# Will this change to a Trainium2 kernel pass its check?

The kernel runs 3 model parts in a row (ast, owsm, falcon3) on the 8 cores of one Trainium2 chip. It is written with Tile and Bass and kept as a source tree under src/, which a build step joins into one file. The check builds it, runs it in the instruction-level simulator with the race detector on, and compares the outputs with a reference. The source before the change passes.

## The change

~~~diff
--- a/src/ast/first.py
+++ b/src/ast/first.py
@@ -8,9 +8,10 @@
 ALU, ACT = mybir.AluOpType, mybir.ActivationFunctionType
 GROUPS = ((0, 1), (2, 3), (4,))
 CORES = ((0, 3), (3, 6), (6, 8))
-BANKS = ((1, 5), (6, 7), (6, 7))
+BANKS = ((6, 7), (1, 5), (6, 7))
+ON_DVE = (2, 1, 1)
 BLOCKS = ((192, 0, 0, 2), (320, 128, 4, 3))
-ROOT, SHIFT = 10, 15
+ROOT = 10
 def load(s):
     x, marks = s.ins["ast_x"][:, :].rearrange("(i p) f -> p i f", p=P), []
     for lo, hi in ((0, 1), (1, 3), (3, 5)):
@@ -35,13 +36,9 @@
         act.wait(act.step(nc.scalar.activation(self.col(ROOT + i), self.col(2 * i + 1), ACT.Ln, bias=self.col(norm.EPS))))
         self.root[i] = act.step(nc.scalar.activation(self.col(ROOT + i), self.col(ROOT + i), ACT.Exp, scale=-0.5))
     def centre(self, i):
-        s, nc, v, act, out, x = self.s, self.nc, self.s.dve, self.s.act, self.s.a["xhats"][:, i], self.s.a["xall"][:, i]
+        s, v = self.s, self.s.dve
         v.wait(self.root[i])
-        if i % 4 == 0:
-            self.centred[i] = v.step(nc.vector.tensor_scalar(out, x, self.col(2 * i), self.col(ROOT + i), ALU.subtract, ALU.mult))
-        else:
-            act.wait(v.step(nc.vector.tensor_scalar(self.col(SHIFT + i), self.col(2 * i), self.col(ROOT + i), -1.0, ALU.mult, ALU.mult)))
-            self.centred[i] = act.step(nc.scalar.activation(out, x, ACT.Identity, bias=self.col(SHIFT + i), scale=self.col(ROOT + i)))
+        self.centred[i] = v.step(self.nc.vector.tensor_scalar(s.a["xhats"][:, i], s.a["xall"][:, i], self.col(2 * i), self.col(ROOT + i), ALU.subtract, ALU.mult))
     def place(self, g, k):
         n = 128 * len(GROUPS[g])
         return BANKS[g][k // 3], self.s.a.bank_bf(BANKS[g][k // 3], 1024)[:, n * (k % 3):n * (k % 3) + n]
@@ -57,7 +54,7 @@
         s, nc, t = self.s, self.nc, 128 * GROUPS[g][0]
         for k in range(KT):
             (b, ps), gain, bias = self.place(g, k), s.cols[0].col("a0g_a", k), s.cols[0].col("a0b_a", k)
-            line, out = (s.act, s.dve)[k // 3], s.a["hallk"][:, k, t:t + 128 * len(GROUPS[g])]
+            line, out = s.dve if k // 3 >= ON_DVE[g] else s.act, s.a["hallk"][:, k, t:t + 128 * len(GROUPS[g])]
             line.wait(self.turned[g], s.cols[0].ready)
             if line is s.dve:
                 self.ready[g, k] = line.step(nc.vector.tensor_scalar(out, ps, gain, bias, ALU.mult, ALU.add))
@@ -79,29 +76,32 @@
         return pe.step(mm)
 def run(s, landed, meanwhile):
     f = First(s, landed)
+    x = s.a["xall"][:, 0]
     s.pe.wait(landed[0])
-    warm.keep(s, 0, 6, s.a["xall"][:, 0])
-    for i in (0, 1):
-        f.stats(i)
-    s.cols[0].turn(s.ident, BIAS_BANK)
-    for i in (0, 1):
-        f.centre(i)
-        f.turn(0, i)
+    warm.keep(s, 0, 6, x)
+    f.stats(0)
+    f.stats(1)
+    s.cols[0].turn(s.ident, 1)
+    f.centre(0)
+    f.turn(0, 0)
+    warm.keep(s, 0, 3, x)
     f.stats(2)
+    f.centre(1)
+    f.turn(0, 1)
+    warm.keep(s, 0, 2, x)
     f.gains(0)
+    biases, row = project.biases(s, 0)
     f.stats(3)
-    for i in (2, 3):
-        f.centre(i)
+    f.centre(2)
+    f.turn(1, 0)
     f.keys_and_queries(0)
-    for j in (0, 1):
-        f.turn(1, j)
     f.stats(4)
+    f.centre(3)
+    f.turn(1, 1)
     f.gains(1)
     f.centre(4)
-    biases, row = project.biases(s, 0)
-    f.keys_and_queries(1, range(3))
     f.turn(2, 0)
-    f.keys_and_queries(1, range(3, KT))
+    f.keys_and_queries(1)
     f.gains(2)
     meanwhile()
     marks = []
--- a/src/ast/project.py
+++ b/src/ast/project.py
@@ -8,8 +8,8 @@
 COLUMNS = {QA: ("q", 0), QB: ("q", 128), KA: ("k", 0), KB: ("k", 128)}
 PART = {"q": 0, "k": 192, "v": 384}
 def biases(s, l):
-    _, columns = fold.bias_columns(s, BIAS_BANK, 0, [(f"a{l}b_{n}", lo, [], []) for n, lo in COLUMNS.values()], [s.qrows.ready()])
-    return columns, fold.value_row(s, BIAS_BANK, f"a{l}b_v", 192, [], [])[1]
+    _, columns = fold.bias_columns(s, 1, 0, [(f"a{l}b_{n}", lo, [], []) for n, lo in COLUMNS.values()], [s.qrows.ready()])
+    return columns, fold.value_row(s, 1, f"a{l}b_v", 192, [], [])[1]
 def prepare(s, l):
     w = s.stream.get(f"a{l}qkv", s.pe, s.dve)
     norm_bias = [s.cols[0].col16(f"a{l}b_a", k) for k in range(KT)]
--- a/src/common/arena.py
+++ b/src/common/arena.py
@@ -30,7 +30,7 @@
 OVER = [
     plan([("raw", [P, 2, P], F32)], FIXED["hidt"][0]), plan([("u32", [P, 1024], F32)], FIXED["hidt"][0]), plan([("biased", [P, 2, 640], F32)], FIXED["hidt"][0]),
     plan([("mixn", [P, 672], BF)], FIXED["send"][0]), plan([("toeplitz", [P, 2, 1152], BF)], OWSM["pair"][0]), plan([("hankel", [P, 2, 1152], BF)], OWSM["mtaps"][0] + 7680),
-    plan([("stage", [P, 3, P], BF)], OWSM["gated"][0]), plan([("xall", [P, 5, 768], BF)], OWSM["taps"][0]), plan([("xhats", [P, 5, 768], BF)], OWSM["mtaps"][0]),
+    plan([("stage", [P, 3, P], BF)], OWSM["gated"][0]), plan([("xall", [P, 5, 768], BF)], OWSM["pair"][0]), plan([("xhats", [P, 5, 768], BF)], ATTEND["v"][0]),
     plan([("fall", [P, C, 8 * T], BF), ("fh", [P, 16, 96], BF), ("fsilu", [P, 2, 384], F32), ("fhid", [P, 8, 96], BF)], ATTEND["hallk"][0]),
     plan([("fpart", [P, 2048], BF), ("fgot", [P, C, 256], BF), ("fres", [P, 256], BF), ("ffin", [P, 256], BF), ("fout", [P, C, 256], BF)], OWSM["taps"][0]),
 ]
--- a/src/common/setup.py
+++ b/src/common/setup.py
@@ -17,24 +17,27 @@
     ones = s.dve.step(nc.vector.memset(a["raw"][:, 0, :], 1.0))
     zeroed = consts.fill(s, s.dve, "qrows")
     s.ident = consts.identity(s, ones)
-    zeroed = [zeroed] + [consts.fill(s, s.dve, n) for n in ("rows", "qt", "kt", "vrow")]
+    for part in (a["qt"][0:64, 0, 320:640], a["qt"][64:128, 0, 0:320], a["qt"][64:128, 1, 0:320], a["kt"][64:128, 1, :], a["vrow"][:]):
+        s.dve.step(nc.vector.memset(part, 0.0))
     s.core(s.pe)
     s.pe.wait(s.ident)
     s.cols = [Columns(s, s.act, 0, ast_plan.columns(ins), ast_plan.BIAS16)]
-    s.stream.allow("a0qkv")
-    s.qrows = Rows(s, "qrows", s.sp, ast_plan.projection_rows(ins) + owsm_plan.projection_rows(ins), zeroed[0])
-    s.rows = Rows(s, "rows", s.sp, ast_plan.rows(ins) + owsm_plan.rows(ins), zeroed[1])
-    s.stream.allow(ast_config.LOADS[0][0])
+    s.qrows = Rows(s, "qrows", s.sp, ast_plan.projection_rows(ins), zeroed)
+    s.stream.allow("a0oB")
+    s.own = Loads(s.tc, "own")
+    s.own.start(nc.sync.dma_start(out=a["y_bf"][0:T, 0:768], in_=ins["ast_x"][bass.ds(s.core(s.sp) * T, T), :]))
     return landed
 def rest(s):
     nc, a, ins = s.nc, s.a, s.ins
-    x = Loads(s.tc, "own")
-    x.start(nc.sync.dma_start(out=a["y_bf"][0:T, 0:768], in_=ins["ast_x"][bass.ds(s.core(s.sp) * T, T), :]))
-    s.pool.wait(x.all())
-    s.own = s.pool.step(nc.gpsimd.tensor_copy(a["x"][0:T, 0:768], a["y_bf"][0:T, 0:768]))
-    s.free.give("y_bf", s.own)
+    zeroed = consts.fill(s, s.dve, "rows")
     consts.fill(s, s.pool, "send")
     s.flip = consts.flip(s)
     s.core(s.pool)
+    s.pool.wait(s.own.all())
+    s.own = s.pool.step(nc.gpsimd.tensor_copy(a["x"][0:T, 0:768], a["y_bf"][0:T, 0:768]))
+    s.free.give("y_bf", s.own)
+    s.rows = Rows(s, "rows", s.sp, ast_plan.rows(ins) + owsm_plan.rows(ins), zeroed)
+    s.qrows.more(s.sp, owsm_plan.projection_rows(ins))
+    s.stream.allow(ast_config.LOADS[0][0])
     s.cols += [Columns(s, s.sp, 1, owsm_plan.columns(ins) + owsm_plan.taps(ins), owsm_plan.BIAS16, 16), Columns(s, s.sp, 2, owsm_plan.merge_taps(ins) + falcon_plan.columns(ins))]
 
--- a/src/common/vectors.py
+++ b/src/common/vectors.py
@@ -2,16 +2,20 @@
 from src.common.order import Loads
 class Rows:
     def __init__(self, s, tile, line, table, zeroed):
-        self.s, self.name, self.where, self.loads = s, tile, {}, Loads(s.tc, tile)
+        self.s, self.name, self.where, self.loads = s, tile, {}, []
         line.wait(zeroed)
+        self.more(line, table)
+    def more(self, line, table):
+        loads = Loads(self.s.tc, f"{self.name}{len(self.loads)}")
+        self.loads.append(loads)
         for r, names, n, src, at in table:
             for i, name in enumerate(names):
                 self.where[name] = (r + i * n, at)
-            self.loads.start(line.eng.dma_start(out=self.tile()[r:r + n * len(names), at:at + src.shape[-1]], in_=src))
+            loads.start(line.eng.dma_start(out=self.tile()[r:r + n * len(names), at:at + src.shape[-1]], in_=src))
     def tile(self):
         return self.s.a[self.name]
     def ready(self):
-        return self.loads.all()
+        return self.loads[-1].all()
     def row(self, name, lo, n):
         at = self.where[name][1] + lo % 1024
         assert at + n <= self.tile().shape[-1]
--- a/src/owsm/project.py
+++ b/src/owsm/project.py
@@ -7,7 +7,7 @@
 def prepare(s):
     nc, v, w = s.nc, s.dve, s.stream.get("oqkv", s.pe, s.dve)
     norm_bias = [s.cols[1].col16("b_a", k) for k in range(KT)]
-    _, biases = fold.bias_columns(s, BIAS_BANK, 0, [(f"b_{n}", 0, [w[:, i, k, :] for k in range(KT)], norm_bias) for i, n in enumerate("qk")], [])
+    _, biases = fold.bias_columns(s, BIAS_BANK, 0, [(f"b_{n}", 0, [w[:, i, k, :] for k in range(KT)], norm_bias) for i, n in enumerate("qk")], [s.qrows.ready()])
     used, row = fold.value_row(s, BIAS_BANK, "b_v", 128, [w[:, V, k, :] for k in range(KT)], norm_bias)
     s.pe.wait(row)
     by_tile = w[:].rearrange("p n k f -> p k n f")
~~~

## Review

The diff moves xall onto the offset of pair and xhats onto the offset of v in src/common/arena.py. Which tiles lie at those offsets, how large are they, and which other tiles does the printed plan put on the same bytes?

~~~text
$ cat -n src/common/arena.py | sed -n '1,75p'
1	from concourse import mybir
2	BF, F32 = mybir.dt.bfloat16, mybir.dt.float32
3	BASE, END = 16512, 229344
4	P, T, C = 128, 80, 8
5	def size(shape, dtype):
6	    n = 1
7	    for d in shape[1:]:
8	        n *= d
9	    return -(-n * (2 if dtype == BF else 4) // 32) * 32
10	def plan(entries, at):
11	    out = {}
12	    for name, shape, dtype in entries:
13	        out[name] = (at, shape, dtype)
14	        at += size(shape, dtype)
15	    return out, at
16	FIXED, AT = plan([
17	    ("ident", [P, P], BF), ("flip", [P, P], BF), ("cols", [P, 384], F32), ("cols16", [P, 32], BF), ("rows", [P, 1024], BF), ("qrows", [P, 640], BF),
18	    ("stats", [P, 64], F32), ("small", [P, 64], F32), ("roots", [P, 16], BF), ("rootb", [P, 2, 320], BF), ("biases", [P, 16], F32), ("x", [P, 1024], F32), ("y_bf", [P, 1024], BF),
19	    ("xhat", [P, 1024], BF), ("xmine", [P, 8 * T], BF), ("hmine", [P, 8, T], BF), ("yt", [P, 8, T], BF), ("hall", [P, C, 6 * T], BF), ("send", [P, 672], BF),
20	    ("recv", [P, C * 84], BF), ("vrow", [P, 192], BF), ("hidt", [P, 24, T], BF), ("spare", [P, 640], BF),
21	], BASE)
22	ATTEND, ATTEND_END = plan([
23	    ("hallk", [P, 6, C * T], BF), ("qt", [P, 2, 640], BF), ("kt", [P, 2, 640], BF), ("v", [P, 5, 192], BF), ("prob", [P, 3, 640], BF), ("probt", [P, 2, 5, P], BF),
24	], AT)
25	OWSM, OWSM_END = plan([
26	    ("hloc", [P, 8, T], BF), ("aext", [P, 8, 82], BF), ("uext", [P, 8, 86], BF), ("edge", [P, 2, 40], BF), ("edges", [P, 10, 2, 40], BF),
27	    ("valid", [P, 96], BF), ("pick", [P, 2, 96], BF), ("gated", [P, 8, 82], BF), ("pair", [P, 16, 82], BF), ("merged", [P, 16, T], BF),
28	    ("taps", [P, 40, P], BF), ("mtaps", [P, 48, P], BF),
29	], ATTEND_END)
30	OVER = [
31	    plan([("raw", [P, 2, P], F32)], FIXED["hidt"][0]), plan([("u32", [P, 1024], F32)], FIXED["hidt"][0]), plan([("biased", [P, 2, 640], F32)], FIXED["hidt"][0]),
32	    plan([("mixn", [P, 672], BF)], FIXED["send"][0]), plan([("toeplitz", [P, 2, 1152], BF)], OWSM["pair"][0]), plan([("hankel", [P, 2, 1152], BF)], OWSM["mtaps"][0] + 7680),
33	    plan([("stage", [P, 3, P], BF)], OWSM["gated"][0]), plan([("xall", [P, 5, 768], BF)], OWSM["taps"][0]), plan([("xhats", [P, 5, 768], BF)], OWSM["mtaps"][0]),
34	    plan([("fall", [P, C, 8 * T], BF), ("fh", [P, 16, 96], BF), ("fsilu", [P, 2, 384], F32), ("fhid", [P, 8, 96], BF)], ATTEND["hallk"][0]),
35	    plan([("fpart", [P, 2048], BF), ("fgot", [P, C, 256], BF), ("fres", [P, 256], BF), ("ffin", [P, 256], BF), ("fout", [P, C, 256], BF)], OWSM["taps"][0]),
36	]
37	RING = OWSM_END
38	PLAN = FIXED | ATTEND | OWSM
39	for over, _ in OVER:
40	    PLAN = PLAN | over
41	assert FIXED["hidt"][0] + size([P, 1280], F32) <= AT and OVER[-2][1] <= ATTEND_END and OVER[-1][1] <= OWSM_END
42	class Arena:
43	    def __init__(self, tc):
44	        self.nc = tc.nc
45	        self.slab = self.nc.alloc_sbuf_tensor("arena", [P, (END - self.nc.sbuf_base) // 2 - 64], BF)
46	        self.psum = self.nc.alloc_psum_tensor("banks", [P, 8, 512], F32)
47	        self.t = {name: self.nc.alloc_sbuf_tensor_at(name, shape, dtype, offset=at) for name, (at, shape, dtype) in PLAN.items()}
48	        self.touched = {}
49	    def __getitem__(self, name):
50	        return self.touch(self.t[name])
51	    def touch(self, tensor):
52	        return self.touched.setdefault(tensor.name, tensor)
53	    def bank(self, b, width, n=1):
54	        return self.psum[:, b:b + n, 0:width] if n > 1 else self.psum[:, b, 0:width]
55	    def bank_bf(self, b, width):
56	        return self.psum[:, b, 0:width // 2].bitcast(BF)
~~~

The sizes show the new xall, 7,680 bytes, covers pair, merged, toeplitz and the first 2,496 bytes of taps and of fpart; the new xhats, 7,680 bytes, lies over v, prob, 1,920 bytes of probt, fsilu, fhid and part of fh. BANKS and the warm.keep calls change too. In src/ast/first.py, who writes and reads xall, xhats and each bank, with which waits?

~~~text
$ cat -n src/ast/first.py | sed -n '1,80p'
1	import concourse.bass as bass
2	from concourse import mybir
3	from src.ast import project
4	from src.ast.config import BIAS_BANK, D, HALF, KT, Q
5	from src.common import norm, warm
6	from src.common.arena import C, P
7	from src.common.order import Loads
8	ALU, ACT = mybir.AluOpType, mybir.ActivationFunctionType
9	GROUPS = ((0, 1), (2, 3), (4,))
10	CORES = ((0, 3), (3, 6), (6, 8))
11	BANKS = ((1, 5), (6, 7), (6, 7))
12	BLOCKS = ((192, 0, 0, 2), (320, 128, 4, 3))
13	ROOT, SHIFT = 10, 15
14	def load(s):
15	    x, marks = s.ins["ast_x"][:, :].rearrange("(i p) f -> p i f", p=P), []
16	    for lo, hi in ((0, 1), (1, 3), (3, 5)):
17	        loads = Loads(s.tc, f"x{lo}")
18	        loads.start(s.nc.sync.dma_start(out=s.a["xall"][:, lo:hi], in_=x[:, lo:hi]))
19	        marks += [loads.all()] * (hi - lo)
20	    return marks
21	class First:
22	    def __init__(self, s, landed):
23	        self.s, self.nc, self.landed = s, s.nc, landed
24	        self.root, self.centred, self.turned, self.ready = {}, {}, {}, {}
25	        self.half = bass.ds((s.core(s.pe) % 2) * HALF, HALF)
26	    def col(self, at, n=1):
27	        return self.s.a["stats"][:, at:at + n]
28	    def stats(self, i):
29	        s, nc, v, act = self.s, self.nc, self.s.dve, self.s.act
30	        v.wait(self.landed[i])
31	        for h in range(2):
32	            mark = v.step(nc.vector.bn_stats(s.a["small"][:, 12 * i + 6 * h:12 * i + 6 * h + 6], s.a["xall"][:, i, 384 * h:384 * h + 384]))
33	        v.wait(mark)
34	        act.wait(v.step(nc.vector.bn_aggr(self.col(2 * i, 2), s.a["small"][:, 12 * i:12 * i + 12])))
35	        act.wait(act.step(nc.scalar.activation(self.col(ROOT + i), self.col(2 * i + 1), ACT.Ln, bias=self.col(norm.EPS))))
36	        self.root[i] = act.step(nc.scalar.activation(self.col(ROOT + i), self.col(ROOT + i), ACT.Exp, scale=-0.5))
37	    def centre(self, i):
38	        s, nc, v, act, out, x = self.s, self.nc, self.s.dve, self.s.act, self.s.a["xhats"][:, i], self.s.a["xall"][:, i]
39	        v.wait(self.root[i])
40	        if i % 4 == 0:
41	            self.centred[i] = v.step(nc.vector.tensor_scalar(out, x, self.col(2 * i), self.col(ROOT + i), ALU.subtract, ALU.mult))
42	        else:
43	            act.wait(v.step(nc.vector.tensor_scalar(self.col(SHIFT + i), self.col(2 * i), self.col(ROOT + i), -1.0, ALU.mult, ALU.mult)))
44	            self.centred[i] = act.step(nc.scalar.activation(out, x, ACT.Identity, bias=self.col(SHIFT + i), scale=self.col(ROOT + i)))
45	    def place(self, g, k):
46	        n = 128 * len(GROUPS[g])
47	        return BANKS[g][k // 3], self.s.a.bank_bf(BANKS[g][k // 3], 1024)[:, n * (k % 3):n * (k % 3) + n]
48	    def turn(self, g, j):
49	        s = self.s
50	        s.pe.wait(self.centred[GROUPS[g][j]])
51	        if j == 0:
52	            s.free.take(s.pe, of=BANKS[g])
53	        for k in range(KT):
54	            mm = self.nc.tensor.transpose(self.place(g, k)[1][:, 128 * j:128 * j + 128], s.a["xhats"][:, GROUPS[g][j], 128 * k:128 * k + 128], s.a["ident"][:])
55	        self.turned[g] = s.pe.step(mm)
56	    def gains(self, g):
57	        s, nc, t = self.s, self.nc, 128 * GROUPS[g][0]
58	        for k in range(KT):
59	            (b, ps), gain, bias = self.place(g, k), s.cols[0].col("a0g_a", k), s.cols[0].col("a0b_a", k)
60	            line, out = (s.act, s.dve)[k // 3], s.a["hallk"][:, k, t:t + 128 * len(GROUPS[g])]
61	            line.wait(self.turned[g], s.cols[0].ready)
62	            if line is s.dve:
63	                self.ready[g, k] = line.step(nc.vector.tensor_scalar(out, ps, gain, bias, ALU.mult, ALU.add))
64	            else:
65	                self.ready[g, k] = line.step(nc.scalar.activation(out, ps, ACT.Identity, bias=bias, scale=gain))
66	            s.free.give(b, self.ready[g, k])
67	    def keys_and_queries(self, g, tiles=range(KT), blocks=BLOCKS):
68	        s, a, pe, w = self.s, self.s.a, self.s.pe, self.s.stream.get("a0qkv")
69	        t, n, (c0, c1) = 128 * GROUPS[g][0], 128 * len(GROUPS[g]), CORES[g]
70	        for k in tiles:
71	            pe.wait(self.ready[g, k])
72	            queries = a["hallk"][:, k, :].rearrange("p (c t) -> p c t", c=C)[:, c0:c1, self.half]
73	            for klo, qlo, kb, qb in blocks:
74	                if k == 0 and g != 1:
75	                    s.free.take(pe, of=[kb + g // 2, *([] if g else [qb])])
76	                out = a.bank(kb + t // 512, 512)[:, t % 512:t % 512 + n]
77	                self.nc.tensor.matmul(out, w[:, k, klo:klo + 128], a["hallk"][:, k, t:t + n], start=k == 0 and g != 1, stop=k == KT - 1, skip_group_check=True)
78	                mm = self.nc.tensor.matmul(a.bank(qb, Q)[:, HALF * c0:HALF * c1], w[:, k, qlo:qlo + 128], queries, start=k == 0 and g == 0, stop=k == KT - 1, skip_group_check=True)
79	        return pe.step(mm)
80	def run(s, landed, meanwhile):
~~~

Lines 18, 32, 41 and 44 show xall's load and reads; line 54 transposes xhats on s.pe; lines 52 and 66 take and give BANKS. The lines stop inside run at 80. What does the rest of run, edited by the diff, do after gains(2), and what does meanwhile precede?

~~~text
$ cat -n src/ast/first.py | sed -n '80,125p'
80	def run(s, landed, meanwhile):
81	    f = First(s, landed)
82	    s.pe.wait(landed[0])
83	    warm.keep(s, 0, 6, s.a["xall"][:, 0])
84	    for i in (0, 1):
85	        f.stats(i)
86	    s.cols[0].turn(s.ident, BIAS_BANK)
87	    for i in (0, 1):
88	        f.centre(i)
89	        f.turn(0, i)
90	    f.stats(2)
91	    f.gains(0)
92	    f.stats(3)
93	    for i in (2, 3):
94	        f.centre(i)
95	    f.keys_and_queries(0)
96	    for j in (0, 1):
97	        f.turn(1, j)
98	    f.stats(4)
99	    f.gains(1)
100	    f.centre(4)
101	    biases, row = project.biases(s, 0)
102	    f.keys_and_queries(1, range(3))
103	    f.turn(2, 0)
104	    f.keys_and_queries(1, range(3, KT))
105	    f.gains(2)
106	    meanwhile()
107	    marks = []
108	    for block in range(2):
109	        done = f.keys_and_queries(2, blocks=BLOCKS[block:block + 1])
110	        kb = BLOCKS[block][2]
111	        keys = s.a.psum[:, kb:kb + 2, :].rearrange("p b f -> p (b f)")[:, 0:640].rearrange("p (i c) -> p i c", i=1)
112	        marks.append(project.evacuate(s, block, keys, (done, done), biases))
113	    return marks, [row]
~~~

Lines 106 to 112 put meanwhile and project.evacuate after gains(2); keys for group 2 use banks 1 and 5 through line 75. Loads is imported from src/common/order.py at line 7: what do a mark, Loads.all, wait, take and give order?

~~~text
$ cat -n src/common/order.py | sed -n '1,80p'
1	class Line:
2	    def __init__(self, tc, eng, name):
3	        self.eng, self.sem, self.n, self.seen = eng, tc.alloc_semaphore(name), 0, {}
4	    def step(self, inst):
5	        inst.then_inc(self.sem, 1)
6	        self.n += 1
7	        return self, self.n
8	    def last(self):
9	        return self, self.n
10	    def wait(self, *marks):
11	        for by, n in marks:
12	            if n > self.seen.get(by, 0):
13	                self.eng.wait_ge(by.sem, n)
14	                self.seen[by] = n
15	class Loads:
16	    def __init__(self, tc, name):
17	        self.sem, self.n = tc.alloc_semaphore(name), 0
18	    def start(self, dma):
19	        dma.then_inc(self.sem, 16)
20	        self.n += 16
21	    def all(self):
22	        return self, self.n
23	class Arrival:
24	    def __init__(self, handle):
25	        self.handle, self.sem, self.n = handle, handle.sem, 0
26	    def add(self, n):
27	        self.n += n
28	        return self, self.n
29	class Credits:
30	    def __init__(self):
31	        self.users = {}
32	    def take(self, *lines, of):
33	        for name in of:
34	            marks = self.users.pop(name, ())
35	            for line in lines:
36	                line.wait(*marks)
37	    def give(self, name, *marks):
38	        self.users[name] = [*self.users.get(name, ()), *marks]
~~~

src/common/order.py showed a Line wait is skipped when seen already covers it, Loads.all snapshots a count, and Credits.take pops the marks of each name it is given. Which places in src call setup, first.run, warm.keep and rest, and where are qrows, xall, toeplitz, taps and the tiles v, prob and probt touched?

~~~text
$ grep -rnE 'first\.(run|load)|setup\.|warm\.|"(xall|xhats|toeplitz|taps|mtaps|hankel|pair|merged|prob|probt|v)"|qrows|\bROWS\b|s\.rows\b|BIAS_BANK =' src
src/schedule.py:38:    x, halves = s.a["x"], setup.begin(s)
src/schedule.py:46:        setup.rest(s)
src/common/tokens.py:7:        s.pe.wait(s.rows.ready())
src/common/tokens.py:10:            self.matmul(m, s.rows.row(bias, 128 * m, 128), s.rows.pick(bias, T), start=m % self.half == 0)
src/common/warm.py:4:        s.pe.wait(s.qrows.ready())
src/common/warm.py:5:        rows = s.a["qrows"]
src/common/arena.py:17:    ("ident", [P, P], BF), ("flip", [P, P], BF), ("cols", [P, 384], F32), ("cols16", [P, 32], BF), ("rows", [P, 1024], BF), ("qrows", [P, 640], BF),
src/common/arena.py:23:    ("hallk", [P, 6, C * T], BF), ("qt", [P, 2, 640], BF), ("kt", [P, 2, 640], BF), ("v", [P, 5, 192], BF), ("prob", [P, 3, 640], BF), ("probt", [P, 2, 5, P], BF),
src/common/arena.py:27:    ("valid", [P, 96], BF), ("pick", [P, 2, 96], BF), ("gated", [P, 8, 82], BF), ("pair", [P, 16, 82], BF), ("merged", [P, 16, T], BF),
src/common/arena.py:28:    ("taps", [P, 40, P], BF), ("mtaps", [P, 48, P], BF),
src/common/arena.py:32:    plan([("mixn", [P, 672], BF)], FIXED["send"][0]), plan([("toeplitz", [P, 2, 1152], BF)], OWSM["pair"][0]), plan([("hankel", [P, 2, 1152], BF)], OWSM["mtaps"][0] + 7680),
src/common/arena.py:33:    plan([("stage", [P, 3, P], BF)], OWSM["gated"][0]), plan([("xall", [P, 5, 768], BF)], OWSM["taps"][0]), plan([("xhats", [P, 5, 768], BF)], OWSM["mtaps"][0]),
src/common/arena.py:35:    plan([("fpart", [P, 2048], BF), ("fgot", [P, C, 256], BF), ("fres", [P, 256], BF), ("ffin", [P, 256], BF), ("fout", [P, C, 256], BF)], OWSM["taps"][0]),
src/common/setup.py:13:    landed = first.load(s)
src/common/setup.py:18:    zeroed = consts.fill(s, s.dve, "qrows")
src/common/setup.py:25:    s.qrows = Rows(s, "qrows", s.sp, ast_plan.projection_rows(ins) + owsm_plan.projection_rows(ins), zeroed[0])
src/common/setup.py:26:    s.rows = Rows(s, "rows", s.sp, ast_plan.rows(ins) + owsm_plan.rows(ins), zeroed[1])
src/common/fold.py:9:        mm = nc.tensor.matmul(ps[:, i:i + 1], s.qrows.row(name, lo, 128), s.qrows.pick(name, 1), start=True, stop=not tiles)
src/common/fold.py:21:    mm = nc.tensor.matmul(ps, s.qrows.pick(name, 128), s.qrows.row(name, 0, n), start=True, stop=not tiles)
src/common/attention.py:16:        return self.s.a["prob"][0:self.tiles[t].nq, t % 3]
src/common/attention.py:50:        self.copied[t] = line.step(copy(s.a["probt"][:, t % 2, :, 0:n], out))
src/common/attention.py:66:            mm = nc.tensor.matmul(s.a.bank(b, 512)[:, at:at + x.nq], x.v(j), s.a["probt"][:, t % 2, j, 0:x.nq], start=j == 0, stop=j == 4)
src/common/hidden.py:3:    s.pe.wait(s.rows.ready())
src/common/hidden.py:6:        s.nc.tensor.matmul(s.a.bank(bank, tiles * n)[:, n * j:n * j + n], s.rows.row(bias, lo + 128 * j, 128), pick(lo + 128 * j), start=j == 0, stop=False, skip_group_check=True)
src/owsm/norm.py:18:    warm.keep(s, WARM_BANK, WARM_NORM)
src/owsm/config.py:6:TURN_BANKS, UNIT_BANKS, GATE_BANKS, UNIT_TURN_BANKS, BIAS_BANK = (4, 5), (2, 3), (0, 1), (6, 7), 7
src/owsm/output.py:15:        out.append(line.step(copy(a["pair"][:, 4 * i:4 * i + 4, :].rearrange("p k t -> p (k t)"), a.bank(b, 4 * WIN))))
src/owsm/edges.py:31:        mark = g.step(nc.gpsimd.tensor_scalar(a["pick"][:, i, 0:WIN], a["valid"][:, 0:WIN], s.rows.pick(name, 1), None, ALU.mult))
src/owsm/mlp.py:29:        hidden.open_bank(s, b, "b_mup", 512 * i, 4, lambda lo: s.rows.pick("b_mup", T, lo))
src/owsm/mlp.py:30:    warm.keep(s, WARM_BANK, WARM_MLP)
src/owsm/project.py:73:        self.marks.append(s.act.step(nc.scalar.copy(a["v"][:, j0:j0 + n, 0:128], a.bank(b, 128 * n).rearrange("p (j f) -> p j f", j=n))))
src/owsm/unit.py:14:        nc.tensor.matmul(a.bank(b, 512)[0:T], s.rows.pick("b_in", T, 1024), s.rows.row("b_in", 1024 + 512 * i, 512), start=True, stop=False)
src/owsm/unit.py:21:        hidden.open_bank(s, b, "b_in", 512 * i, 4, lambda lo: s.rows.pick("b_in", T, lo))
src/owsm/merge.py:17:                nc.tensor.matmul(out, a["ident"][:], a["pair"][:, f, 1:T + 1], start=True, stop=False)
src/owsm/merge.py:19:                    mm = nc.tensor.matmul(out, a["mtaps"][:, MERGE_TAPS * f + j, :], a["pair"][:, f, j:j + T], start=False, stop=j == MERGE_TAPS - 1)
src/owsm/merge.py:23:            done = line.step(copy(a["merged"][:, 8 * h + k0:8 * h + k0 + n, :].rearrange("p k t -> p (k t)"), a.bank(b, T * n)))
src/owsm/merge.py:27:    return tail(s, "merge", a["merged"], copied, [8 * h + k for h in ORDER for k in range(8)], lambda b, mark: norm.stat(s, b, a["x"][0:T, 512 * b:512 * b + 512], mark))
src/owsm/taps.py:4:PLACES = [("taps", "tap", TAPS, k, j) for k in range(8) for j in range(TAPS)] + [("mtaps", "mtap", MERGE_TAPS, k, j) for k in range(16) for j in range(MERGE_TAPS)]
src/owsm/attend.py:14:            bias, b = a["toeplitz"][:, h, 512 - 128 * i:1152 - 128 * i], MIX[(5 * h + i) % 2]
src/owsm/attend.py:15:            tiles.append(Tile(a["qt"][:, h, 128 * i:128 * i + 128], a["kt"][:, 0, :], lambda j: a["v"][:, j, 0:128], 128, 5 * h + i, (b, 0), (b, ROOT), ready, bias))
(63 lines in all)
~~~

setup.begin and rest are called at src/schedule.py:38 and 46; the hits show toeplitz read at src/owsm/attend.py:14, v and prob touched in attention, qrows touched in src/common/warm.py:5. None of the hits printed (the output stops short of its 63 lines) showed toeplitz or taps being written by that name. In what order does schedule.py run first.run, rest, toeplitz and taps work relative to the AST blocks?

~~~text
$ cat -n src/schedule.py | sed -n '1,75p'
1	from src.ast import config as ast_config
2	from src.ast import layer as ast_layer
3	from src.ast import norm as ast_norm
4	from src.ast import plan as ast_plan
5	from src.common import setup
6	from src.common.arena import BF, T
7	from src.common.exchange import CORES, Exchange
8	from src.common.section import section
9	from src.common.state import State
10	from src.common.stream import Stream
11	from src.falcon3 import config as falcon_config
12	from src.falcon3 import down, hidden
13	from src.falcon3 import norm as falcon_norm
14	from src.falcon3 import plan as falcon_plan
15	from src.owsm import config as owsm_config
16	from src.owsm import edges
17	from src.owsm import layer as owsm_layer
18	from src.owsm import norm as owsm_norm
19	from src.owsm import plan as owsm_plan
20	from src.owsm import positions
21	from src.owsm import taps
22	class Result:
23	    def __init__(self, s, name, width):
24	        self.s, self.name, self.width = s, name, width
25	        self.rows, self.home = s.nc.dram_tensor(name, [640, width], BF, addr_space="Shared"), s.tc.alloc_semaphore(name + "_home")
26	    def send(self, after):
27	        self.got, gone = self.s.exchange.gather(self.name, self.rows[:, :], self.s.a["y_bf"][0:T, 0:self.width], "R t d -> S (R t) d", after)
28	        self.s.free.give("y_bf", gone)
29	    def arrive(self):
30	        self.s.pool.wait(self.got)
31	        self.s.nc.gpsimd.drain().then_inc(self.home, 1)
32	    def done(self):
33	        return self.home, 1, [self.rows[:, :]]
34	    def store(self, out):
35	        s = self.s
36	        s.nc.sync.dma_start(out=out[:, :], in_=self.rows[:, :], max_dma_last_dim=512, cond=s.core(s.sp) == 0)
37	def ast(s):
38	    x, halves = s.a["x"], setup.begin(s)
39	    clean, made, hankel = [], [], []
40	    def columns():
41	        s.dve.wait(s.own)
42	        for i, c in enumerate(s.cols[1:]):
43	            c.turn(s.ident, ast_config.TURN_BANKS[i])
44	        clean.append(edges.clear(s))
45	    def first():
46	        setup.rest(s)
47	        hankel.append(positions.load(s))
48	    def diagonals(l):
49	        made.append(taps.build(s, l, ast_config.LAYERS))
50	    def bias():
51	        s.toeplitz = positions.flip(s, hankel[0])
52	    def nothing():
53	        pass
54	    for l in range(ast_config.LAYERS):
55	        others = [bias if l else first, nothing if l else columns, lambda: diagonals(l)]
56	        each = owsm_norm.stats(s) if l == ast_config.LAYERS - 1 else ast_norm.stats(s, s.a["x"])
57	        halves = ast_layer.run(s, l, x, halves, others, each)
58	    return halves, made[-1], clean[0]
59	def run(tc, ins, outs):
60	    s = State(tc, ins, outs)
61	    nc, a = s.nc, s.a
62	    y0, y1 = Result(s, "y0", 768), Result(s, "y1", 1024)
63	    names = ast_config.EXCHANGES + owsm_config.EXCHANGES + falcon_config.EXCHANGES
64	    shared = [a[n][:] for n in ("hall", "recv", "edges", "fall", "fgot", "fout")] + [y0.rows[:, :], y1.rows[:, :]]
65	    with nc.allow_low_precision("bf16 matmul operands"), tc.collective(replica_groups=CORES, shared_outs=shared, sems=2 * len(names)) as handle:
66	        s.exchange = Exchange(s, handle, names)
67	        pieces = ast_plan.pieces(ins) + owsm_plan.pieces(ins) + falcon_plan.pieces(ins)
68	        s.stream = Stream(tc, s.sp, s.pe, a.touch, pieces)
69	        with section(s, "layers", [y0.done()]):
70	            halves, made, clean = ast(s)
71	            mark = owsm_layer.branches(s, *owsm_layer.attention(s, halves, clean, y0), made)
72	            got = falcon_norm.send(s, mark)
73	        y0.store(outs[0])
74	        with section(s, "falcon", [y1.done()]):
75	            hid = hidden.run(s, falcon_norm.gain(s, got), lambda mark: y1.send([mark]))
~~~

src/schedule.py:46 runs rest inside layer 0's first other work, taps.build is last there (line 49) and flip waits for layer 1. The diff's biases touch src/ast/project.py, while its setup.py zeroes parts of qt and kt and the whole of vrow. Which halves of qt and kt does it write, who writes v, and is the zeroed part the whole part needed?

~~~text
$ cat -n src/ast/project.py | sed -n '1,80p'
1	import concourse.bass as bass
2	from concourse import mybir
3	from src.ast.config import BIAS_BANK, HALF, KT, Q, WARM_BANK, WARM_GATHER
4	from src.common import fold, warm
5	from src.common.arena import C
6	ALU, ACT = mybir.AluOpType, mybir.ActivationFunctionType
7	QA, QB, KA, KB = range(4)
8	COLUMNS = {QA: ("q", 0), QB: ("q", 128), KA: ("k", 0), KB: ("k", 128)}
9	PART = {"q": 0, "k": 192, "v": 384}
10	def biases(s, l):
11	    _, columns = fold.bias_columns(s, BIAS_BANK, 0, [(f"a{l}b_{n}", lo, [], []) for n, lo in COLUMNS.values()], [s.qrows.ready()])
12	    return columns, fold.value_row(s, BIAS_BANK, f"a{l}b_v", 192, [], [])[1]
13	def prepare(s, l):
14	    w = s.stream.get(f"a{l}qkv", s.pe, s.dve)
15	    norm_bias = [s.cols[0].col16(f"a{l}b_a", k) for k in range(KT)]
16	    columns = [(f"a{l}b_{n}", lo, [w[:, k, PART[n] + lo:PART[n] + lo + 128] for k in range(KT)], norm_bias) for n, lo in COLUMNS.values()]
17	    _, biases = fold.bias_columns(s, BIAS_BANK, 0, columns, [s.qrows.ready(), s.cols[0].ready])
18	    used, row = fold.value_row(s, BIAS_BANK, f"a{l}b_v", 192, [w[:, k, 384:576] for k in range(KT)], norm_bias)
19	    s.pe.wait(row)
20	    return fold.gains(s, w, w, [s.cols[0].col(f"a{l}g_a", k) for k in range(KT)], [used]), biases
21	def bias(s, c, rows=slice(0, 128)):
22	    return s.a["biases"][rows, c:c + 1]
23	def keys_and_queries(s, l, got, folded, biases):
24	    nc, a, pe, w = s.nc, s.a, s.pe, s.stream.get(f"a{l}qkv")
25	    hall = a["hall"][:].rearrange("p c (k t) -> p c k t", k=KT)
26	    warm.keep(s, WARM_BANK, WARM_GATHER[l])
27	    half = bass.ds((s.core(pe) % 2) * HALF, HALF)
28	    def keys(i):
29	        return lambda k: hall[:, 4 * i:4 * i + 4, k, :]
30	    products = [(b, lo, rhs) for lo, q, (k0, k1, qb) in ((192, 0, (0, 1, 2)), (320, 128, (4, 5, 3))) for b, lo, rhs in
31	                ((k0, lo, keys(0)), (k1, lo, keys(1)), (qb, q, lambda k: hall[:, :, k, half]))]
32	    s.free.take(pe, of=[b for b, _, _ in products])
33	    pe.wait(folded)
34	    done = {}
35	    for h in range(2):
36	        pe.wait(got[h])
37	        for b, lo, rhs in products:
38	            for k in range(3 * h, 3 * h + 3):
39	                mm = nc.tensor.matmul(a.bank(b, Q), w[:, k, lo:lo + 128], rhs(k), start=k == 0, stop=k == KT - 1)
40	            if h:
41	                done[b] = pe.step(mm)
42	    return [evacuate(s, i, a.bank(4 * i, Q, 2), (done[4 * i + 1], done[2 + i]), biases) for i in range(2)]
43	def evacuate(s, block, keys, done, biases):
44	    nc, a, n, (kb, qb) = s.nc, s.a, (128, 64)[block], ((0, 2), (4, 3))[block]
45	    s.act.wait(done[0], biases)
46	    out = a["kt"][0:n, block, :].rearrange("p (i c) -> p i c", i=keys.shape[1])
47	    copied = s.act.step(nc.scalar.activation(out, keys[0:n], ACT.Identity, bias=bias(s, (KA, KB)[block], slice(0, n))))
48	    for b in (kb, kb + 1):
49	        s.free.give(b, copied)
50	    s.dve.wait(done[1], biases)
51	    for h in range(2 - block):
52	        rows = slice(64 * h, 64 * h + 64)
53	        out = a["qt"][rows, block, Q * h:Q * h + Q]
54	        mark = s.dve.step(nc.vector.tensor_scalar(out, a.bank(qb, Q)[rows], bias(s, (QA, QB)[block], rows), 0.125, ALU.add, ALU.mult))
55	    s.free.give(qb, mark)
56	    return copied, mark
57	def relay(s, got):
58	    nc, a = s.nc, s.a
59	    for h in range(2):
60	        s.pool.wait(got[h])
61	        for i in range(2):
62	            src = a["hall"][:, 4 * i:4 * i + 4].rearrange("p c (k t) -> p k c t", k=KT)[:, 3 * h:3 * h + 3]
63	            mark = s.pool.step(nc.gpsimd.tensor_copy(a["hallk"][:, 3 * h:3 * h + 3].rearrange("p k (c t) -> p k c t", c=C)[:, :, 4 * i:4 * i + 4], src))
64	    return [mark]
65	class Values:
66	    def __init__(self, s, l, relayed):
67	        self.s, self.l, self.relayed, self.marks = s, l, relayed, []
68	    def part(self, i):
69	        s, nc, a, pe = self.s, self.s.nc, self.s.a, self.s.pe
70	        b, n, w = (6, 7, 6)[i], (2, 2, 1)[i], s.stream.get(f"a{self.l}qkv")
71	        pe.wait(*self.relayed)
72	        s.free.take(pe, of=[b])
73	        for j in range(n):
74	            t, out = 128 * (2 * i + j), a.bank(b, 384)[:, 192 * j:192 * j + 192]
75	            nc.tensor.matmul(out, a["ident"][:, 0:1].broadcast_to([128, 128]), a["vrow"][:], start=True, stop=False)
76	            for k in range(KT):
77	                mm = nc.tensor.matmul(out, a["hallk"][:, k, t:t + 128], w[:, k, 384:576], start=False, stop=k == KT - 1)
78	        used = pe.step(mm)
79	        line, copy = ((s.act, nc.scalar.copy), (s.dve, nc.vector.tensor_copy), (s.act, nc.scalar.copy))[i]
80	        line.wait(used)
~~~

Lines 47 to 54 write kt[0:n, block] and the qt blocks; the engine of the copy chosen at line 79 waits at line 80 for a PE mark. The hazards to weigh: bank 1 shared by columns, biases and group 1; qrows.more overwriting qrows under PE reads; xall over toeplitz and taps. What do fold.bias_columns and value_row take, wait for and give?

~~~text
$ cat -n src/common/fold.py | sed -n '1,50p'
1	from concourse import mybir
2	ALU = mybir.AluOpType
3	def bias_columns(s, bank, at, columns, after):
4	    nc, pe, n = s.nc, s.pe, len(columns)
5	    pe.wait(*after)
6	    s.free.take(pe, of=[bank])
7	    ps = s.a.bank(bank, n)
8	    for i, (name, lo, tiles, norm_bias) in enumerate(columns):
9	        mm = nc.tensor.matmul(ps[:, i:i + 1], s.qrows.row(name, lo, 128), s.qrows.pick(name, 1), start=True, stop=not tiles)
10	        for k, w in enumerate(tiles):
11	            mm = nc.tensor.matmul(ps[:, i:i + 1], w, norm_bias[k], start=False, stop=k == len(tiles) - 1)
12	    used = pe.step(mm)
13	    s.dve.wait(used)
14	    done = s.dve.step(nc.vector.tensor_copy(s.a["biases"][:, at:at + n], ps))
15	    s.free.give(bank, done)
16	    return used, done
17	def value_row(s, bank, name, n, tiles, norm_bias):
18	    nc, pe = s.nc, s.pe
19	    s.free.take(pe, of=[bank])
20	    ps = s.a.bank(bank, n)
21	    mm = nc.tensor.matmul(ps, s.qrows.pick(name, 128), s.qrows.row(name, 0, n), start=True, stop=not tiles)
22	    for k, w in enumerate(tiles):
23	        mm = nc.tensor.matmul(ps, norm_bias[k].broadcast_to([128, 128]), w, start=False, stop=k == len(tiles) - 1)
24	    used = pe.step(mm)
25	    s.dve.wait(used)
26	    done = s.dve.step(nc.vector.tensor_copy(s.a["vrow"][0:1, 0:n], ps[0:1]))
27	    s.free.give(bank, done)
28	    return used, done
29	def gains(s, out, w, columns, after):
30	    v = s.dve
31	    v.wait(*after)
32	    for k, c in enumerate(columns):
33	        mark = v.step(s.nc.vector.tensor_scalar(out[:, k], w[:, k], c, None, ALU.mult))
34	    return mark
~~~

fold.py lines 6, 15, 19 and 27 make bias_columns and value_row take and give their bank around a DVE copy, so bank 1 passes on through marks. In src/owsm, which code writes toeplitz, hankel, taps and the window tiles, on which engine and after which waits, given that the new xall lies under toeplitz, pair and taps?

~~~text
$ grep -rnE 'memset|"?toeplitz|hankel|def (load|flip|clear|build)|in PLACES|PLACES\[|a\[name\]|a\[n\]|a\[tile|\.ready|\.touch|affine|positions|fill\(|line\.wait|pool\.wait|g\.wait|stage' src/owsm
src/owsm/norm.py:26:        line.wait(mark)
src/owsm/norm.py:33:        line.wait(halves[half][1], copied[0], copied[1])
src/owsm/norm.py:47:    s.pool.wait(*after)
src/owsm/output.py:14:        line.wait(marks[i])
src/owsm/edges.py:7:def clear(s):
src/owsm/edges.py:9:    g.step(nc.gpsimd.memset(s.a["edges"][:], 0.0))
src/owsm/edges.py:10:    g.step(nc.gpsimd.memset(s.a["valid"][:], 1.0))
src/owsm/edges.py:11:    return g.step(nc.gpsimd.memset(s.a["edge"][:], 1.0))
src/owsm/edges.py:14:    g.wait(*ready, cleared)
src/owsm/edges.py:22:    g.wait(got)
src/owsm/edges.py:29:    g.wait(mark)
src/owsm/layer.py:17:    s.dve.wait(clean, s.toeplitz)
src/owsm/mlp.py:15:        line.wait(mark)
src/owsm/project.py:16:def clear(s):
src/owsm/project.py:19:    g.step(s.nc.gpsimd.memset(s.a["mixn"][:], 0.0))
src/owsm/project.py:21:        g.wait(g.last())
src/owsm/project.py:22:        g.step(s.nc.gpsimd.memset(s.a["qt"][64 - 64 * h:128 - 64 * h, h, :], 0.0))
src/owsm/project.py:23:    g.wait(g.last())
src/owsm/project.py:53:        s.pool.wait(got[h])
src/owsm/unit.py:39:        line.wait(mark)
src/owsm/merge.py:22:            line.wait(mark)
src/owsm/taps.py:5:def build(s, part, parts):
src/owsm/taps.py:7:    s.dve.wait(s.cols[1].ready, s.cols[2].ready)
src/owsm/taps.py:8:    for tile, name, m, k, j in PLACES[n * part // parts:n * (part + 1) // parts]:
src/owsm/taps.py:9:        mark = s.dve.step(s.nc.vector.tensor_scalar(s.a[tile][:, m * k + j, :], s.a["ident"][:], s.cols[1 if name == "tap" else 2].col(f"{name}{j}", k), None, ALU.mult))
src/owsm/attend.py:14:            bias, b = a["toeplitz"][:, h, 512 - 128 * i:1152 - 128 * i], MIX[(5 * h + i) % 2]
src/owsm/attend.py:22:    Pipeline(s, tiles, lambda t: t % 3 != 0, part, finish).run({0: lambda: values.part(0), 1: lambda: values.part(1), 3: values.ready} | hooks)
src/owsm/positions.py:6:def load(s):
src/owsm/positions.py:7:    loads = Loads(s.tc, "positions")
src/owsm/positions.py:10:        loads.start(s.nc.sync.dma_start(out=s.a["hankel"][:, h, :], in_=bass.AP(tensor=src.tensor, offset=src.offset, ap=[[1, P], [1, WIDTH]])))
src/owsm/positions.py:12:def flip(s, loads):
src/owsm/positions.py:18:        s.dve.wait(s.pe.step(nc.tensor.matmul(a.bank(b, PART), a["flip"][:], a["hankel"][:, h, at:at + PART], start=True, stop=True)))
src/owsm/positions.py:19:        mark = s.dve.step(nc.vector.tensor_copy(a["toeplitz"][:, h, at:at + PART], a.bank(b, PART)))
~~~

src/owsm/edges.py:9-11 clear edges, valid and edge, none of them inside xall; taps.py:7-9 writes taps on s.dve after cols ready; flip writes toeplitz on s.dve after a PE mark. In src/ast, where is the first other work, hence rest with qrows.more, passed as meanwhile, and how are qt, kt, LOADS and BIAS_BANK used?

~~~text
$ grep -rnE 'meanwhile|others|LOADS|"qt"\]|"kt"\]|Tile\(|allow|WARM_BANK|BIAS_BANK =|BIAS_BANK, |first\b|\.own\b|def projection_rows|def pieces|def rows|return \[\(|start\(' src/ast
src/ast/first.py:4:from src.ast.config import BIAS_BANK, D, HALF, KT, Q
src/ast/first.py:18:        loads.start(s.nc.sync.dma_start(out=s.a["xall"][:, lo:hi], in_=x[:, lo:hi]))
src/ast/first.py:80:def run(s, landed, meanwhile):
src/ast/first.py:106:    meanwhile()
src/ast/norm.py:2:from src.ast.config import D, KT, TURN_BANKS, WARM_BANK, WARM_NORM
src/ast/norm.py:11:        warm.keep(s, WARM_BANK, WARM_NORM)
src/ast/config.py:4:LOADS = [("a0down0", "a1up1"), ("a1down5", "out1")]
src/ast/config.py:6:TURN_BANKS, OUT_BANKS, BACK_BANKS, UP_BANKS, BIAS_BANK, WARM_BANK = (4, 5), (0, 1), (4, 5), (2, 3, 6, 7), 7, 6
src/ast/output.py:2:from src.ast.config import BACK_BANKS, KT, OUT_BANKS, WARM_BANK, WARM_SCATTER
src/ast/output.py:9:    warm.keep(s, WARM_BANK, WARM_SCATTER)
src/ast/layer.py:1:from src.ast import attend, feed, first, norm, output, project
src/ast/layer.py:2:from src.ast.config import LOADS
src/ast/layer.py:3:def run(s, l, x, halves, others, each):
src/ast/layer.py:5:        ready, relayed = first.run(s, halves, others[0])
src/ast/layer.py:8:        others[0]()
src/ast/layer.py:10:        s.stream.allow(LOADS[l][0], s.pe.last())
src/ast/layer.py:13:    s.stream.allow(LOADS[l][1], s.exchange.left(f"scatter_a{l}"))
src/ast/layer.py:14:    others[1]()
src/ast/layer.py:16:    return feed.run(s, l, out, others[2], each)
src/ast/feed.py:9:def run(s, l, halves, meanwhile, each):
src/ast/feed.py:15:    meanwhile()
src/ast/project.py:3:from src.ast.config import BIAS_BANK, HALF, KT, Q, WARM_BANK, WARM_GATHER
src/ast/project.py:11:    _, columns = fold.bias_columns(s, BIAS_BANK, 0, [(f"a{l}b_{n}", lo, [], []) for n, lo in COLUMNS.values()], [s.qrows.ready()])
src/ast/project.py:12:    return columns, fold.value_row(s, BIAS_BANK, f"a{l}b_v", 192, [], [])[1]
src/ast/project.py:17:    _, biases = fold.bias_columns(s, BIAS_BANK, 0, columns, [s.qrows.ready(), s.cols[0].ready])
src/ast/project.py:18:    used, row = fold.value_row(s, BIAS_BANK, f"a{l}b_v", 192, [w[:, k, 384:576] for k in range(KT)], norm_bias)
src/ast/project.py:26:    warm.keep(s, WARM_BANK, WARM_GATHER[l])
src/ast/project.py:46:    out = a["kt"][0:n, block, :].rearrange("p (i c) -> p i c", i=keys.shape[1])
src/ast/project.py:53:        out = a["qt"][rows, block, Q * h:Q * h + Q]
src/ast/plan.py:4:def pieces(ins):
src/ast/plan.py:17:def rows(ins):
src/ast/plan.py:19:    return [(0, names("up"), FF // 1024, up, 0), (6, names("o"), 1, ins["ast_b_o"][:, :], 0), (8, names("down"), 1, ins["ast_b_down"][:, :], 0)]
src/ast/plan.py:20:def projection_rows(ins):
src/ast/plan.py:21:    return [(0, names(n), 1, ins["ast_b_" + n][:, :], 192 * i) for i, n in enumerate("qkv")]
src/ast/plan.py:23:    return [([f"a{l}{n}" for l in range(LAYERS)], ins["ast_" + n][:, :].rearrange("l (k f) -> (l k) f", f=128)) for n in ("g_a", "b_a", "g_m", "b_m")]
src/ast/attend.py:16:            tiles.append(Tile(a["qt"][:, b, off + lo:off + lo + n], a["kt"][:, b, :], lambda j, v0=v0: a["v"][:, j, v0:v0 + 128], n, h, (MIX[0], lo), (MIX[1], lo), ready[b]))
~~~

src/ast/layer.py:5 passes others[0] as meanwhile, so rest runs after biases in program order; LOADS at config.py:4 names a0down0. The diff now allows a0oB before the own load and a0down0 later. In src/common/stream.py, imported in schedule.py:10, can the extra pieces block SP, overlap xall, or leave a get unstarted?

~~~text
$ cat -n src/common/stream.py | sed -n '1,70p'
1	from src.common import arena
2	from src.common.order import Loads
3	LANES, SHORT = 3, 2048
4	class Piece:
5	    def __init__(self, name, shape, parts, late=False):
6	        self.name, self.shape, self.parts, self.late = name, shape, parts, late
7	        self.bytes = arena.size(shape, arena.BF)
8	def by_rows(name, src):
9	    k = src.shape[0] // 128
10	    return Piece(name, [128, k, src.shape[1]], [((slice(None), j), src[128 * j:128 * j + 128, :]) for j in range(k)])
11	class Stream:
12	    def __init__(self, tc, sp, pe, touch, pieces):
13	        self.nc, self.sp, self.pe, self.touch, self.pieces = tc.nc, sp, pe, touch, pieces
14	        self.lanes = [Loads(tc, f"lane{i}") for i in range(LANES)]
15	        self.index = {p.name: i for i, p in enumerate(pieces)}
16	        self.next, self.limit, self.gates, self.marks, self.used, self.tile, self.landed = 0, 0, {}, {}, [], {}, {}
17	        at, live = arena.RING, []
18	        for i, p in enumerate(pieces):
19	            if at + p.bytes > arena.END:
20	                at = arena.RING
21	            p.at, at = at, at + p.bytes
22	            p.need = max((j + 1 for j, q in live if q.at < p.at + p.bytes and p.at < q.at + q.bytes), default=0)
23	            live = [(j, q) for j, q in live if j >= p.need] + [(i, p)]
24	    def allow(self, last, *marks):
25	        self.gates[self.limit] = marks
26	        self.limit = self.index[last] + 1
27	        self.run()
28	    def run(self):
29	        while self.next < self.limit and self.pieces[self.next].need <= len(self.used):
30	            p, lane = self.pieces[self.next], self.lanes[self.next % LANES]
31	            self.sp.wait(lane.all(), *self.gates.pop(self.next, ()), *self.used[p.need - 1:p.need] if p.need else ())
32	            t = self.tile[p.name] = self.touch(self.nc.alloc_sbuf_tensor_at("w_" + p.name, p.shape, arena.BF, offset=p.at))
33	            for where, src in p.parts:
34	                lane.start(self.nc.sync.dma_start(out=t[where], in_=src, max_dma_last_dim=SHORT))
35	            self.landed[p.name] = lane.all()
36	            self.next += 1
37	    def get(self, name, *lines):
38	        for line in lines or (self.pe,):
39	            line.wait(self.landed[name])
40	        return self.touch(self.tile[name])
41	    def done(self, name, mark):
42	        last = self.index[name]
43	        for i in range(len(self.used), last + 1):
44	            if i == last or not self.pieces[i].late:
45	                self.marks.setdefault(i, mark)
46	        while len(self.used) in self.marks:
47	            self.used.append(max([self.marks[len(self.used)], *self.used[-1:]], key=lambda m: m[1]))
48	        self.run()
~~~

stream.py:17-40 shows SP waits for a lane's earlier loads, gate marks given to allow and used marks, ring pieces lie from arena.RING, and get needs a landed piece. Open are bank 1 in cols[0].turn, warm.keep's bank 0 with repeated use, and the name a0oB. Which lines of src take and give a bank parameter, and where is the oB piece named?

~~~text
$ grep -rnE '\bbank[],)]|[}]o[AB{]|oB"|"AB"|rows\[[^"]*0:|def keep|range\(count|def pick' src
src/common/warm.py:1:def keep(s, bank, n, rows=None):
src/common/warm.py:2:    s.free.take(s.pe, of=[bank])
src/common/warm.py:7:        mm = s.nc.tensor.matmul(s.a.bank(bank, 512), rows[:, 0:128], rows[:, 0:512], start=True, stop=True)
src/common/vectors.py:19:    def pick(self, name, n, lo=0):
src/common/vectors.py:35:    def turn(self, ident, bank):
src/common/vectors.py:37:        out = s.a.bank_bf(bank, P)[:, 0:n]
src/common/vectors.py:39:        s.free.take(s.pe, of=[bank])
src/common/vectors.py:46:        s.free.give(bank, self.ready)
src/common/fold.py:3:def bias_columns(s, bank, at, columns, after):
src/common/fold.py:6:    s.free.take(pe, of=[bank])
src/common/fold.py:7:    ps = s.a.bank(bank, n)
src/common/fold.py:15:    s.free.give(bank, done)
src/common/fold.py:17:def value_row(s, bank, name, n, tiles, norm_bias):
src/common/fold.py:19:    s.free.take(pe, of=[bank])
src/common/fold.py:20:    ps = s.a.bank(bank, n)
src/common/fold.py:27:    s.free.give(bank, done)
src/common/hidden.py:2:def open_bank(s, bank, bias, lo, tiles, pick, n=T):
src/common/hidden.py:4:    s.free.take(s.pe, of=[bank])
src/common/hidden.py:6:        s.nc.tensor.matmul(s.a.bank(bank, tiles * n)[:, n * j:n * j + n], s.rows.row(bias, lo + 128 * j, 128), pick(lo + 128 * j), start=j == 0, stop=False, skip_group_check=True)
src/ast/output.py:7:    wa, wb = s.stream.get(f"a{l}oA"), s.stream.get(f"a{l}oB")
src/ast/output.py:14:    s.stream.done(f"a{l}oB", product.mark)
src/ast/plan.py:10:        out.append(Piece(f"a{l}oA", [128, 4, D], [((ALL, g), wo[0:128, g]) for g in range(4)]))
src/ast/plan.py:11:        out.append(Piece(f"a{l}oB", [128, 4, D], [((slice(64, 128), g), wo[128:192, g]) for g in range(4)]))
~~~

The last lines answer both questions: warm.py:2, vectors.py:39, fold.py and hidden.py:4 take their bank, vectors.py:46 and fold.py giving it back, and plan.py:11 names the piece a0oB. Whether warm.keep gives its bank, and the offsets used in src/ast/attend.py, were not shown. Does the changed kernel pass the check, with the memory, bank and queue hazards weighed on the printed lines?

## Verdict

1. The change moves xall over pair, merged, toeplitz and 2,496 bytes of taps, moves xhats over v, prob and probt, rotates banks, splits the qrows load and narrows zeroing.
2. xall: taps.py:7-9 writes taps on s.dve after cols ready, and the flip at positions.py:18-19 writes toeplitz after a PE mark, scheduled in layer 1 (schedule.py:55). edges.py:9-11 clears tiles outside xall. DVE's last read of xall, centre(4), comes earlier.
3. xhats: the transposes (first.py:54) precede the value matmuls on PE; the copying engine waits for their mark at project.py:80. The prob and probt writers were not opened; likely they follow PE scores.
4. Bank 1 passes through take and give in vectors.py:39-46 and fold.py:6-27 before turn(1, 0) takes it.
5. qrows.more: rest runs at first.py:106, after biases. DVE waits for both PE uses (fold.py:13, 25) before the rows fill; SP waits for that fill before the second load. This overwrite weighs most and comes out ordered.
6. Zeroing: project.py:46-54 writes the complement in kt and in the three used qt quarters. qt[:, 1, 320:640] is written neither there nor by the new zeroing; attend.py:16 likely skips it, but its offsets were not read, so this stays open.
7. SP: stream.py:29-34 waits for lane loads, gate marks (none given in setup.py) or used pieces; a0oB exists (plan.py:11). No cycle appears.

Forecast: passes.

## The check

~~~text
tile_stack_ast_owsm_falcon3.py: 45 modules, 1634 lines
Relative error of output 0 in the simulator: 4.370e-03
Relative error of output 1 in the simulator: 5.423e-03
Relative error of output 2 in the simulator: 6.230e-03
1 passed
~~~

## What the pass rests on

The changed kernel passed, as forecast. The overwrite of qrows by the second load weighed most in the trace; its safety likely rests on SP waiting, inside Rows, for the DVE fill of rows. Which partitions and columns does owsm's projection_rows fill, and do they overlap the columns that bias_columns and value_row read?

~~~text
$ grep -rnE 'projection_rows|return \[\(.*names|ins\["owsm_b_|def row\(|self\.where|qrows\.|line\.wait\(zeroed\)|def fill|192 \* i|128 \* i\) for' src
src/common/warm.py:4:        s.pe.wait(s.qrows.ready())
src/common/setup.py:25:    s.qrows = Rows(s, "qrows", s.sp, ast_plan.projection_rows(ins), zeroed)
src/common/setup.py:40:    s.qrows.more(s.sp, owsm_plan.projection_rows(ins))
src/common/consts.py:13:def fill(s, line, name, value=0.0):
src/common/vectors.py:5:        self.s, self.name, self.where, self.loads = s, tile, {}, []
src/common/vectors.py:6:        line.wait(zeroed)
src/common/vectors.py:13:                self.where[name] = (r + i * n, at)
src/common/vectors.py:19:    def row(self, name, lo, n):
src/common/vectors.py:20:        at = self.where[name][1] + lo % 1024
src/common/vectors.py:24:        r = self.where[name][0] + lo // 1024
src/common/vectors.py:29:        self.s, self.where, self.block, self.loads, self.at16 = s, {}, block, Loads(s.tc, f"cols{block}"), at16
src/common/vectors.py:34:                self.where[name] = 128 * block + self.rows + i * (k // len(names))
src/common/vectors.py:38:        self.first16, self.n16 = (self.where[also16[0]], also16[1]) if also16 else (0, 0)
src/common/vectors.py:52:        at = self.where[name] + k
src/common/vectors.py:55:        at = self.where[name] + k - self.first16 + self.at16
src/common/fold.py:9:        mm = nc.tensor.matmul(ps[:, i:i + 1], s.qrows.row(name, lo, 128), s.qrows.pick(name, 1), start=True, stop=not tiles)
src/common/fold.py:21:    mm = nc.tensor.matmul(ps, s.qrows.pick(name, 128), s.qrows.row(name, 0, n), start=True, stop=not tiles)
src/owsm/project.py:10:    _, biases = fold.bias_columns(s, BIAS_BANK, 0, [(f"b_{n}", 0, [w[:, i, k, :] for k in range(KT)], norm_bias) for i, n in enumerate("qk")], [s.qrows.ready()])
src/owsm/plan.py:15:        src = ins["owsm_b_" + n][:].rearrange("(r f) -> r f", f=1024)
src/owsm/plan.py:19:def projection_rows(ins):
src/owsm/plan.py:20:    return [(2, ["b_" + n], 1, ins["owsm_b_" + n][:].rearrange("(r f) -> r f", r=1), 128 * i) for i, n in enumerate("qkv")]
src/ast/project.py:11:    _, columns = fold.bias_columns(s, 1, 0, [(f"a{l}b_{n}", lo, [], []) for n, lo in COLUMNS.values()], [s.qrows.ready()])
src/ast/project.py:17:    _, biases = fold.bias_columns(s, BIAS_BANK, 0, columns, [s.qrows.ready(), s.cols[0].ready])
src/ast/plan.py:7:        parts = [((ALL, ALL, slice(192 * i, 192 * i + 192)), ins["ast_w_" + n][l].rearrange("(k p) n -> p k n", p=128)) for i, n in enumerate("qkv")]
src/ast/plan.py:19:    return [(0, names("up"), FF // 1024, up, 0), (6, names("o"), 1, ins["ast_b_o"][:, :], 0), (8, names("down"), 1, ins["ast_b_down"][:, :], 0)]
src/ast/plan.py:20:def projection_rows(ins):
src/ast/plan.py:21:    return [(0, names(n), 1, ins["ast_b_" + n][:, :], 192 * i) for i, n in enumerate("qkv")]
~~~

The changed tree now stands in src/, so src/common/vectors.py, edited by the diff, holds the split Rows class. What do row, pick and ready return there, that is, which partitions does a PE read of qrows cover?

~~~text
$ cat -n src/common/vectors.py | sed -n '1,60p'
1	from src.common.arena import P
2	from src.common.order import Loads
3	class Rows:
4	    def __init__(self, s, tile, line, table, zeroed):
5	        self.s, self.name, self.where, self.loads = s, tile, {}, []
6	        line.wait(zeroed)
7	        self.more(line, table)
8	    def more(self, line, table):
9	        loads = Loads(self.s.tc, f"{self.name}{len(self.loads)}")
10	        self.loads.append(loads)
11	        for r, names, n, src, at in table:
12	            for i, name in enumerate(names):
13	                self.where[name] = (r + i * n, at)
14	            loads.start(line.eng.dma_start(out=self.tile()[r:r + n * len(names), at:at + src.shape[-1]], in_=src))
15	    def tile(self):
16	        return self.s.a[self.name]
17	    def ready(self):
18	        return self.loads[-1].all()
19	    def row(self, name, lo, n):
20	        at = self.where[name][1] + lo % 1024
21	        assert at + n <= self.tile().shape[-1]
22	        return self.tile()[:, at:at + n]
23	    def pick(self, name, n, lo=0):
24	        r = self.where[name][0] + lo // 1024
25	        one = self.s.a["ident"][:, r:r + 1]
26	        return one if n == 1 else one.broadcast_to([P, n])
27	class Columns:
28	    def __init__(self, s, line, block, table, also16=(), at16=0):
29	        self.s, self.where, self.block, self.loads, self.at16 = s, {}, block, Loads(s.tc, f"cols{block}"), at16
30	        self.rows = 0
31	        for names, src in table:
32	            k = src.shape[0]
33	            for i, name in enumerate(names):
34	                self.where[name] = 128 * block + self.rows + i * (k // len(names))
35	            self.loads.start(line.eng.dma_start(out=s.a["stage"][self.rows:self.rows + k, block, :], in_=src))
36	            self.rows += k
37	        assert self.rows <= P
38	        self.first16, self.n16 = (self.where[also16[0]], also16[1]) if also16 else (0, 0)
39	    def turn(self, ident, bank):
40	        s, n = self.s, self.rows
41	        out = s.a.bank_bf(bank, P)[:, 0:n]
42	        s.pe.wait(ident, self.loads.all())
43	        s.free.take(s.pe, of=[bank])
44	        s.dve.wait(s.pe.step(s.nc.tensor.transpose(out, s.a["stage"][0:n, self.block, :], s.a["ident"][0:n, 0:n])))
45	        at = slice(128 * self.block, 128 * self.block + n)
46	        self.ready = s.dve.step(s.nc.vector.tensor_copy(s.a["cols"][:, at], out))
47	        if self.n16:
48	            lo = self.first16 - 128 * self.block
49	            self.ready = s.dve.step(s.nc.vector.tensor_copy(s.a["cols16"][:, self.at16:self.at16 + self.n16], out[:, lo:lo + self.n16]))
50	        s.free.give(bank, self.ready)
51	    def col(self, name, k):
52	        at = self.where[name] + k
53	        return self.s.a["cols"][:, at:at + 1]
54	    def col16(self, name, k):
55	        at = self.where[name] + k - self.first16 + self.at16
56	        return self.s.a["cols16"][:, at:at + 1]
~~~

vectors.py:22 returns all partitions of qrows columns, while owsm/plan.py:20 writes partition 2 from column 0 on, so the PE bias reads and the second load share bytes; line 6, run for rows, holds SP back. Does the race detector judge two such accesses by semaphores alone, or by simulated time?

~~~text
$ grep -rnE 'RaceCondition|race detector|happens.before|vector clock' lib/concourse
(library or docs, not printed)
~~~

The grep gave no rule; it pointed to lib/concourse/race_detector.pyi, whose lines 41 and 42 name RaceCondition and SemaphoreRace and whose line 141 speaks of completion proofs. What do lines 56 to 134 there say about a DMA write against a PE read of the same core?

~~~text
$ cat -n lib/concourse/race_detector.pyi | sed -n '56,134p'
(library or docs, not printed)
~~~

The diff edits src/common/setup.py. Which waits stand on SP in rest ahead of qrows.more, and is the wait inside Rows at vectors.py:6 for the rows fill the last one before it?

~~~text
$ cat -n src/common/setup.py | sed -n '1,45p'
1	from src.ast import config as ast_config
2	from src.ast import first
3	from src.ast import plan as ast_plan
4	from src.common import consts, norm
5	import concourse.bass as bass
6	from src.common.arena import T
7	from src.common.order import Loads
8	from src.common.vectors import Columns, Rows
9	from src.falcon3 import plan as falcon_plan
10	from src.owsm import plan as owsm_plan
11	def begin(s):
12	    nc, a, ins = s.nc, s.a, s.ins
13	    landed = first.load(s)
14	    s.table("natural_log_exp")
15	    for c, eps in ((norm.EPS, 1e-5), (norm.EPS6, 1e-6)):
16	        s.act.wait(s.dve.step(nc.vector.memset(a["stats"][:, c:c + 1], eps)))
17	    ones = s.dve.step(nc.vector.memset(a["raw"][:, 0, :], 1.0))
18	    zeroed = consts.fill(s, s.dve, "qrows")
19	    s.ident = consts.identity(s, ones)
20	    for part in (a["qt"][0:64, 0, 320:640], a["qt"][64:128, 0, 0:320], a["qt"][64:128, 1, 0:320], a["kt"][64:128, 1, :], a["vrow"][:]):
21	        s.dve.step(nc.vector.memset(part, 0.0))
22	    s.core(s.pe)
23	    s.pe.wait(s.ident)
24	    s.cols = [Columns(s, s.act, 0, ast_plan.columns(ins), ast_plan.BIAS16)]
25	    s.qrows = Rows(s, "qrows", s.sp, ast_plan.projection_rows(ins), zeroed)
26	    s.stream.allow("a0oB")
27	    s.own = Loads(s.tc, "own")
28	    s.own.start(nc.sync.dma_start(out=a["y_bf"][0:T, 0:768], in_=ins["ast_x"][bass.ds(s.core(s.sp) * T, T), :]))
29	    return landed
30	def rest(s):
31	    nc, a, ins = s.nc, s.a, s.ins
32	    zeroed = consts.fill(s, s.dve, "rows")
33	    consts.fill(s, s.pool, "send")
34	    s.flip = consts.flip(s)
35	    s.core(s.pool)
36	    s.pool.wait(s.own.all())
37	    s.own = s.pool.step(nc.gpsimd.tensor_copy(a["x"][0:T, 0:768], a["y_bf"][0:T, 0:768]))
38	    s.free.give("y_bf", s.own)
39	    s.rows = Rows(s, "rows", s.sp, ast_plan.rows(ins) + owsm_plan.rows(ins), zeroed)
40	    s.qrows.more(s.sp, owsm_plan.projection_rows(ins))
41	    s.stream.allow(ast_config.LOADS[0][0])
42	    s.cols += [Columns(s, s.sp, 1, owsm_plan.columns(ins) + owsm_plan.taps(ins), owsm_plan.BIAS16, 16), Columns(s, s.sp, 2, owsm_plan.merge_taps(ins) + falcon_plan.columns(ins))]
~~~

The setup lines answer that lines 39 and 40 are the pair: Rows waits for the rows fill, then qrows.more starts. Does starting qrows.more one line earlier, ahead of that wait, make the detector report the qrows bytes?

The second qrows load writes partition 2 from column 0, bytes that the PE reads of fold.py:9 cover, since vectors.py:22 takes all partitions; the read of fold.py:21 starts at column 384 (src/ast/plan.py:21). SP is held at vectors.py:6 for the DVE fill of rows, which follows the DVE waits for both PE reads at fold.py:13 and 25. Started ahead of that wait, the load likely has no order with those reads, and the race detector should report a data race on qrows, on a write by DMA against reads by PE.

~~~diff
--- a/src/common/setup.py
+++ b/src/common/setup.py
@@ -36,8 +36,8 @@
     s.pool.wait(s.own.all())
     s.own = s.pool.step(nc.gpsimd.tensor_copy(a["x"][0:T, 0:768], a["y_bf"][0:T, 0:768]))
     s.free.give("y_bf", s.own)
+    s.qrows.more(s.sp, owsm_plan.projection_rows(ins))
     s.rows = Rows(s, "rows", s.sp, ast_plan.rows(ins) + owsm_plan.rows(ins), zeroed)
-    s.qrows.more(s.sp, owsm_plan.projection_rows(ins))
     s.stream.allow(ast_config.LOADS[0][0])
     s.cols += [Columns(s, s.sp, 1, owsm_plan.columns(ins) + owsm_plan.taps(ins), owsm_plan.BIAS16, 16), Columns(s, s.sp, 2, owsm_plan.merge_taps(ins) + falcon_plan.columns(ins))]
 
~~~

The build should succeed, and the simulator should stop with a RaceCondition that names the DMA write into qrows and a PE matmul that reads those bytes; no deadlock and no wrong values should come first.

~~~text
tile_stack_ast_owsm_falcon3.py: 45 modules, 1634 lines
E   concourse.bass_interp.WorkerRaceCondition: Worker process crashed during simulation: 1 (exit code 1), 2 (exit code 1), 3 (exit code 1), 4 (exit code 1), 5 (exit code 1), 6 (exit code 1), 7 (exit code 1), 8 (exit code 1)
E   Worker 1 raised bass_rust.RaceCondition: Single-core race (core 0)
E   WRITE(timed_kernel/qrows_99) without proper synchronization with prior op READ(timed_kernel/qrows_99) which is PE instruction #25, but this WRITE is only synchronized with PE instructions through #0. The current op is SDMA packets on HWDGE queue of SP (qSPDynamicHW) engines 0 (#18 on engine 0).
E   Prior Instruction I-274 :  PE Matmult wait:S[qrows0]>=48 out=[dt.float32@banks_set+512:[[4096, 128], [1, 1]]] in=[dt.bfloat16@timed_kernel/ident_94_set:[[128, 128], [1, 1]], dt.bfloat16@timed_kernel/qrows_99_set:[[640, 128], [1, 128]]] start_tensor_calc=True stop_tensor_calc=True tile_size=(128, 128) tile_position=(0, 0)  layer=timed_kernel
E   Current Instruction I-412 :  SP DMACopy out=[dt.bfloat16@timed_kernel/qrows_99_set+1280:[[640, 1], [1, 128]]] in=[dt.bfloat16@owsm_b_q_set:[[128, 1], [1, 128]]] queue=qSPDynamicHW mode=Copy oob_is_err=True cce_op=AluOpType.bypass single_packet=False ant_dge_precooked=True  update:S[qrows1]+=16 layer=timed_kernel
E   Prior READ AP: PhysicalAccessPattern(ap=[[640, 128], [1, 128]], offset=0, dtype=dt.bfloat16, dynamic_ap_info=None, memref='timed_kernel/qrows_99', memsetref='timed_kernel/qrows_99_set', shape_register=None, bass_ap=None)
E   Current WRITE AP: PhysicalAccessPattern(ap=[[640, 1], [1, 128]], offset=1280, dtype=dt.bfloat16, dynamic_ap_info=None, memref='timed_kernel/qrows_99', memsetref='timed_kernel/qrows_99_set', shape_register=None, bass_ap=None)
E   Shadow view of prior READ:99
E   Shadow view of current WRITE:168
E   Prior Instruction Traceback:
E     File "test_sim_stack_ast_owsm_falcon3.py", line 1161, in test_tile_stack_ast_owsm_falcon3
E       _rtest()
E     File "test_sim_stack_ast_owsm_falcon3.py", line 867, in test_tile_stack_ast_owsm_falcon3
E       _ret = tile_stack_ast_owsm_falcon3_kernel(tc, ins, outs)
E     File "src/main.py:9, in tile_stack_ast_owsm_falcon3_kernel
E       schedule__run(tc, ins, outs)
E     File "src/schedule.py:70, in schedule__run
E       halves, made, clean = schedule__ast(s)
E     File "src/schedule.py:57, in schedule__ast
E       halves = ast_layer__run(s, l, x, halves, others, each)
E     File "src/ast/layer.py:5, in ast_layer__run
E       ready, relayed = ast_first__run(s, halves, others[0])
E     File "src/ast/first.py:93, in ast_first__run
E       biases, row = ast_project__biases(s, 0)
E     File "src/ast/project.py:11, in ast_project__biases
E       _, columns = common_fold__bias_columns(s, 1, 0, [(f"a{l}b_{n}", lo, [], []) for n, lo in ast_project__COLUMNS.values()], [s.qrows.ready()])
E     File "src/common/fold.py:9, in common_fold__bias_columns
E       mm = nc.tensor.matmul(ps[:, i:i + 1], s.qrows.row(name, lo, 128), s.qrows.pick(name, 1), start=True, stop=not tiles)
E   Current Instruction Traceback:
E     File "test_sim_stack_ast_owsm_falcon3.py", line 1161, in test_tile_stack_ast_owsm_falcon3
E       _rtest()
E     File "test_sim_stack_ast_owsm_falcon3.py", line 867, in test_tile_stack_ast_owsm_falcon3
E       _ret = tile_stack_ast_owsm_falcon3_kernel(tc, ins, outs)
E     File "src/main.py:9, in tile_stack_ast_owsm_falcon3_kernel
E       schedule__run(tc, ins, outs)
E     File "src/schedule.py:70, in schedule__run
E       halves, made, clean = schedule__ast(s)
E     File "src/schedule.py:57, in schedule__ast
E       halves = ast_layer__run(s, l, x, halves, others, each)
E     File "src/ast/layer.py:5, in ast_layer__run
...
E     File "src/common/vectors.py:14, in more
E       loads.start(line.eng.dma_start(out=self.tile()[r:r + n * len(names), at:at + src.shape[-1]], in_=src))
E   caused by RuntimeError: in instruction I-412: OpDebugInfo(OpDebugInfoData { op_name: None, tensorizer_id: None, filename: Some("tile_stack_ast_owsm_falcon3.py"), lineno: Some(840), bass_funcname: Some("common_vectors__Rows.more"), kernel_name: Some("test_tile_stack_ast_owsm_falcon3:timed_kernel"), 
E   (The other workers' errors are in this exception's `raised`, and on stderr.)
1 failed
~~~

## Why

The second qrows load, started at src/common/setup.py:40, writes partition 2 of columns that the PE matmuls at fold.py:9 read across all partitions. In the passing version, DVE waits for those matmuls at fold.py:13, then fills rows (setup.py:32); SP waits for that fill at vectors.py:6 before starting the load. Swapping lines 39 and 40 of setup.py put the load ahead of that wait and gave a RaceCondition: the SP DMA's write to qrows was synchronized with PE only through instruction #0, while the read was #25. The runs do not isolate the moves of xall and xhats, the bank rotation or the narrowed zeroing. In these versions, qrows held where PE waited for the OWSM load before the AST bias reads or the load waited behind those reads, and failed where neither order stood.

Read before the verdict: src/common/arena.py:1-75, src/ast/first.py:1-80, src/ast/first.py:80-125, src/common/order.py:1-80, src/schedule.py:1-75, src/ast/project.py:1-80, src/common/fold.py:1-50, src/common/stream.py:1-70.
